# Will this change to a Trainium2 kernel pass its check?

The kernel runs 3 model parts in a row (starcoder3, gmlpb, pe) on the 8 cores of one Trainium2 chip. It is written with Tile and Bass and kept as a source tree under src/, which a build step joins into one file. The check builds it, runs it in the instruction-level simulator with the race detector on, and compares the outputs with a reference. The source before the change passes.

## The change

~~~diff
--- a/src/common/exchange.py
+++ b/src/common/exchange.py
@@ -1,4 +1,5 @@
 from src.common.clock import Count
+from src.common.kit import ALU
 ALL = [list(range(8))]
 LANES = 6
 class Exchange:
@@ -6,15 +7,33 @@
         self.tc, self.pool, self.n = tc, pool, 0
         self.lanes = [Count(tc, f"sent{i}") for i in range(LANES)]
         self.last = [None] * LANES
+    def _lane(self):
+        i = self.n % LANES
+        self.n += 1
+        self.pool.wait(self.last[i])
+        return i, self.lanes[i]
     def _send(self, name, out, in_, after, sizes, **form):
         arrived = Count(self.tc, "x_" + name)
-        lane = self.lanes[self.n % LANES]
-        self.pool.wait(self.last[self.n % LANES], *after)
         barrier = {} if self.n else dict(bir_kernel_barrier=ALL)
+        i, lane = self._lane()
+        self.pool.wait(*after)
         self.pool.e.remote_dma_broadcast_einops(out, in_, arrived.sem, lane.sem, sizes=sizes or None, **form, **barrier)
-        self.last[self.n % LANES] = self.read = lane.expect(self.pool.e.remote_dma_broadcast_local_sem_inc)
-        self.n += 1
+        self.last[i] = self.read = lane.expect(self.pool.e.remote_dma_broadcast_local_sem_inc)
         return arrived.expect(16)
+    def signal(self, name, after=()):
+        arrived = Count(self.tc, "x_" + name)
+        i, lane = self._lane()
+        self.pool.wait(*after)
+        ins = self.pool.e.remote_sem_update_broadcast(arrived.sem, lane.sem).ins
+        self.last[i] = lane.expect(ins.local_sem_inc())
+        return arrived.expect(ins.remote_sem_inc())
+    def pull(self, name, out, in_, pattern, ready, **sizes):
+        read = Count(self.tc, "x_" + name)
+        i, lane = self._lane()
+        self.pool.wait(ready)
+        ins = self.pool.e.remote_dma_broadcast_einops(out, in_, read.sem, lane.sem, reduce=pattern, op=ALU.add, sizes=sizes or None).ins
+        self.last[i] = lane.expect(self.pool.e.remote_dma_broadcast_local_sem_inc)
+        return self.last[i], read.expect(ins.remote_sem_inc())
     def gather(self, name, out, in_, pattern, after=(), **sizes):
         return self._send(name, out, in_, after, sizes, repeat=pattern)
     def scatter(self, name, out, in_, pattern, after=(), **sizes):
--- a/src/gmlp/enter.py
+++ b/src/gmlp/enter.py
@@ -5,7 +5,7 @@
 from src.gmlp.config import N, P
 def norm_in(s, b, x, ready, ring):
     dve, pe, sm = s.dve, s.pe, s.gsm
-    dve.wait(ready)
+    dve.wait(*ready)
     dve.wait(dve.mark(dve.e.bn_stats(sm[:P, 0:6], x)))
     dve.wait(dve.mark(dve.e.bn_aggr(sm[:P, 6:8], sm[:P, 0:6])))
     norm.rsqrt1(s, sm[:P, 7:8], sm[:P, 8:9], sm[:P, 9:10], sm[:P, 10:11])
@@ -25,7 +25,7 @@
     rows, ones = s.bin_rows[b], s.c["ones"]
     for j in range(3):
         i, ps = ring.take(pe)
-        pe.wait(s.m["ghT"], s.m["win", b][0], s.m["win", b][2], s.m["bin", b])
+        pe.wait(s.m["ghT"], s.m["win", b], s.m["bin", b])
         for k in range(4):
             for h in (0, 1):
                 c = h * 1536 + j * 512
--- a/src/gmlp/gate.py
+++ b/src/gmlp/gate.py
@@ -46,7 +46,7 @@
     copied = act.mark(act.e.copy(s.gpT, half(ps)[:, :768].rearrange("p (k t) -> p k t", k=12)))
     ring.give(i, copied)
     i, ps = ring.take(pe)
-    pe.wait(s.m["wout", b][0], s.m["wout", b][6], s.m["bout"])
+    pe.wait(s.m["wout", b], s.m["bout"])
     pe.e.matmul(ps[:P, :], lhsT=s.c["ones"][96:97, :P], rhs=s.bout_rows[b], start=True, stop=False)
     pe.wait(copied)
     for k in range(12):
--- a/src/gmlp/order.py
+++ b/src/gmlp/order.py
@@ -3,30 +3,35 @@
 from src.star.order import fill
 def run(s):
     ring, big = s.banks.ring(1, 2), s.banks.ring(3, 4)
-    x, ready = s.y0[:64, :512], s.m["y0", 0]
+    x, ready = s.y0[:64, :512], [s.m["y0", 0, 0]]
     for b in (0, 1):
         if b == 0:
-            pos.turn(s, 0, ring, s.act)
-            plan.load_block1(s, [*s.m["got", 0], (s.pe, s.pe.n)])
+            plan.load_block1(s, [(s.pe, s.pe.n)])
         enter.norm_in(s, b, x, ready, ring)
         fill(s, 2)
         enter.project(s, b, big)
         if b == 0:
             win0_over = (s.pe, s.pe.n)
-        fill(s, 1)
+            pos.turn(s, 0, ring, s.act)
+            plan.load_pos1(s)
+            fill(s, 1)
+        else:
+            fill(s, 3)
         enter.send_side(s, b)
-        fill(s, 3)
+        fill(s, 2)
         gate.mix(s, b, big)
         if b == 0:
             pos.turn(s, 1, ring, s.act)
-        fill(s, 2)
+            fill(s, 1)
+        else:
+            fill(s, 2)
         if b == 0:
             plan.load_wout1(s, [s.m["gate"]])
         out = (s.gX, s.y1)[b]
-        ready = gate.leave(s, b, ring, x, out)
+        ready = [gate.leave(s, b, ring, x, out)]
         if b == 0:
             eplan.load(s, [win0_over, (s.pe, s.pe.n)])
         x = out
-    gate.send(s, ready)
+    gate.send(s, ready[0])
     s.m["block1_over"] = [(s.pe, s.pe.n), (s.dve, s.dve.n), (s.act, s.act.n)]
 
--- a/src/gmlp/plan.py
+++ b/src/gmlp/plan.py
@@ -8,7 +8,7 @@
     d = region(s, "D")
     s.wpos_raw = d.take("wpos_raw", [128, 4, 512])
     old = region(s, "G", s.xown_byte)
-    s.posT = [d.take("posT0", [128, 4, 512]), old.take("posT1", [128, 4, 512])]
+    s.posT = [old.take(f"posT{b}", [128, 4, 512]) for b in (0, 1)]
     s.gX = d.take("gX", [64, 512], F32)
     s.gxn, s.ghT = d.take("gxn", [64, 512]), d.take("ghT", [128, 4, 64])
     s.uv = d.take("uv", [128, 1536])
@@ -28,15 +28,16 @@
     s.m["bout"] = [st.load(s.bout_rows[b], ins[N + f"b_out{b}"].unsqueeze(0)) for b in (0, 1)]
 def _rows(s, out, b):
     return [s.stream.load(out[32 * i : 32 * i + 1, :], b[i * 1024 : (i + 1) * 1024].unsqueeze(0)) for i in range(3)]
-def load_second(s, up_over):
+def load_second(s, up_over, quiet):
     st, ins = s.stream, s.ins
-    s.m["wpos", 0] = st.load(s.wpos_raw, rows(ins[N + "w_pos0"]), up_over)
+    s.m["wpos", 0] = st.load(s.wpos_raw, rows(ins[N + "w_pos0"]), [*up_over, *quiet])
     s.m["gsbs"] = []
     for b in (0, 1):
         s.m["gsbs"] += [st.load(s.gs[b], ins[N + f"g_s{b}"].partition_broadcast(128)), st.load(s.bs[b], ins[N + f"b_s{b}"].partition_broadcast(128))]
 def load_block1(s, after):
     s.m["win", 1] = s.stream.slices(s.win[1], rows(s.ins[N + "w_in1"]), 1, after)
     s.m["bin", 1] = _rows(s, s.rows_c, s.ins[N + "b_in1"])
+def load_pos1(s):
     s.m["wpos", 1] = s.stream.load(s.wpos_raw, rows(s.ins[N + "w_pos1"]), s.m["pos_turned", 0])
 def load_wout1(s, after):
     s.m["wout", 1] = s.stream.slices(s.wout[1], rows(s.ins[N + "w_out1"]), 6, after)
--- a/src/gmlp/pos.py
+++ b/src/gmlp/pos.py
@@ -9,7 +9,7 @@
             last = pe.e.transpose(half(ps)[:, r * 128 : (r + 1) * 128], s.wpos_raw[:, p, r * 128 : (r + 1) * 128], s.c["ident"])
         done = pe.mark(last)
         reads.append(done)
-        clock.wait(done, *([s.m["residual_sent"]] if b else []))
+        clock.wait(done, s.m["residual_sent"], s.m["h_read"])
         out, src = s.posT[b][:, :, p * 128 : (p + 1) * 128], half(ps)[:, :512].rearrange("p (r q) -> p r q", r=4)
         mark = clock.mark(clock.e.copy(out, src) if clock is s.act else clock.e.tensor_copy(out, src))
         ring.give(i, mark)
--- a/src/pe/attend.py
+++ b/src/pe/attend.py
@@ -9,7 +9,7 @@
     s.m["es", u] = (b, ps, pe.mark(last))
 def soften(s, u, ring):
     b, ps, mark = s.m["es", u]
-    s.m["ep", u] = softmax.rows(s, b, ps, T, mark, ring, s.e_soft, s.pool)
+    s.m["ep", u] = softmax.rows(s, b, ps, T, mark, ring, s.e_soft, s.dve)
 def turn(s, u, ring):
     h, t = UNITS[u]
     clock = s.dve if u % 2 else s.act
@@ -31,5 +31,5 @@
     s.m["emix", h] = s.dve.mark(s.dve.e.tensor_copy(s.emix[hs, :], ps[hs, :T]))
     ring.give(b, s.m["emix", h])
 def send(s):
-    s.m["emixall"] = s.exchange.gather("emix", s.emixall, s.emix, "R p t -> S p R t", [s.m["emix", h] for h in (0, 1)])
+    s.m["emixall"] = s.exchange.gather("emix", s.emixall, s.emix, "R p t -> S p R t", [*(s.m["emix", h] for h in (0, 1)), *s.m["down_over"]])
 
--- a/src/pe/order.py
+++ b/src/pe/order.py
@@ -1,11 +1,12 @@
 from src.common import consts
 from src.pe import attend, enter, mlp, out, plan, qkv
+from src.star import down
 from src.star.order import fill
 def run(s):
     B = s.banks.ring
     consts.build_late(s)
     qkv.tables(s, B(1, 2))
-    fill(s, 3)
+    fill(s, 4)
     enter.own_columns(s, s.pid["pool"])
     enter.normalise(s, [B(i) for i in (1, 2, 3, 4)])
     big, small = B(1, 2), B(3, 4)
@@ -13,7 +14,7 @@
         qkv.evacuate(s, n, qkv.block(s, n, big), big, small)
     qkv.turn_v(s, small)
     fill(s, 99)
-    s.m["down_over"] = [(s.pe, s.pe.n), (s.act, s.act.n), (s.dve, s.dve.n), s.exchange.read]
+    s.m["down_over"] = down.over(s)
     plan.load_last(s, s.m["down_over"])
     sr, tr, mr = B(0, 1, 2), B(3, 4), B(5)
     for u in range(8):
--- a/src/pe/plan.py
+++ b/src/pe/plan.py
@@ -26,9 +26,10 @@
     g = region(s, "G", 2304, 4864)
     s.ecos, s.esin = g.take("ecos", [128, T]), g.take("esin", [128, T])
     s.eraw = [g.take(f"eraw{i}", [128, TILES, 32]) for i in range(2)]
-    q = region(s, "G", s.xown_byte + 4096, s.q_byte)
-    s.ewide = Ring([q.take("ewide0", [128, TILES, 128])])
-    s.e_rope = [Ring([q.take(f"erope_{n}{i}", [128, T]) for i in range(2)]) for n in "sab"]
+    q = region(s, "G", s.xown_byte, s.xown_byte + 4096)
+    r = region(s, "G", s.xown_byte + 8192, s.q_byte)
+    s.ewide = Ring([r.take("ewide0", [128, TILES, 128])])
+    s.e_rope = [Ring([x.take(f"erope_{n}{i}", [128, T]) for i in range(2)]) for n, x in zip("sab", (q, q, r))]
     s.est, s.egot_st, s.etot = q.take("est", [128, TILES, 2], F32), q.take("egot_st", [128, 8, TILES, 2], F32), q.take("etot", [128, TILES, 2], F32)
     s.esmall, s.eln = q.take("esmall", [128, 3, TILES], F32), q.take("eln", [128, TILES, 8], F32)
 def load_early(s, after):
--- a/src/star/attend.py
+++ b/src/star/attend.py
@@ -29,12 +29,12 @@
 def soften(s, u, ring):
     b, ps, n, mark = s.m["s", u]
     if u == 0:
-        for e in (s.dve, s.act, s.pool):
+        for e in (s.dve, s.act):
             e.wait(s.m["rows_gone"])
-    s.m["p", u] = softmax.rows(s, b, ps, n, mark, ring, s.soft, s.pool)
+    s.m["p", u] = softmax.rows(s, b, ps, n, mark, ring, s.soft, s.dve)
 def turn(s, u, ring):
     t, h = UNITS[u]
-    clock = s.dve if u % 2 else s.act
+    clock = s.dve if u % 2 and t < 3 else s.act
     if h == 0:
         s.pT_now, s.m["pT"] = s.pT.open(), []
     i, pT, credit = s.pT_now
--- a/src/star/down.py
+++ b/src/star/down.py
@@ -1,29 +1,31 @@
 from src.common.clock import Ring
-from src.common.fold import fold
-from src.common.kit import rows
+from src.common.kit import ALU, rows
 from src.common.plan import region
 from src.star.config import N, CHUNKS, TILES, D
 def place(s):
     s.wd = region(s, "B").take("wd", [128, 6, D])
     e = region(s, "E")
-    s.part = Ring([e.take(f"part{i}", [128, TILES, 512]) for i in range(2)])
-    s.got = [e.take(f"got{i}", [128, 8, 512]) for i in range(2)]
+    s.part = Ring([e.take(f"part{i}", [128, TILES, 512]) for i in range(3)])
+    s.red = Ring([e.take(f"red{i}", [80, 512]) for i in range(2)])
     s.rows_a, s.rows_b = e.take("rows_a", [128, 1024]), e.take("rows_b", [128, 1024])
+    s.bd80 = e.take("bd80", [80, D])
     s.y0 = region(s, "C").take("y0", [80, D])
     s.all0 = [s.nc.dram_tensor(f"all0_{j}", [640, 512], s.y0.dtype) for j in range(6)]
 def load(s, after):
-    b = s.ins[N + "b_down"]
-    s.m["rows_a"] = [s.stream.load(s.rows_a[32 * i : 32 * i + 1, :], b[i * 1024 : (i + 1) * 1024].unsqueeze(0), after) for i in range(3)]
+    s.m["bd80"] = s.stream.load(s.bd80, s.ins[N + "b_down"].partition_broadcast(80), after)
     s.m["wd"] = s.stream.slices(s.wd, rows(s.ins[N + "w_down"]), 1)
 def send_residual(s):
     s.m["x2s"] = s.exchange.scatter("x2", s.x2s, s.x2, "R (S p) i f -> S (i p) R f", [s.m["x2", t] for t in range(TILES)])
     s.m["residual_sent"] = s.exchange.read
+def add_bias(s):
+    x = s.x2s.rearrange("p R f -> p (R f)")
+    s.dve.wait(s.m["x2s"], s.m["bd80"])
+    s.m["x2b"] = s.dve.mark(s.dve.e.tensor_tensor(x, x, s.bd80, ALU.add))
 def open_block(s, j):
     i, slot, credit = s.part.open()
-    if j < 2:
+    if j < 3:
         credit = [*credit, *s.m["mixall_read"]]
     s.m["part", j] = (i, slot, credit)
-    s.m["got", j] = []
 def partial(s, j, t, ring, clock):
     pe = s.pe
     _, slot, credit = s.m["part", j]
@@ -38,24 +40,28 @@
     out = slot[:, t]
     s.m["partial", j, t] = clock.mark(clock.e.copy(out, ps) if clock is s.act else clock.e.tensor_copy(out, ps))
     ring.give(b, s.m["partial", j, t])
-def send(s, j, t0, n):
-    i, slot, _ = s.m["part", j]
-    ready = [s.m["partial", j, t] for t in range(t0, t0 + n)]
-    out = s.got[j % 2][16 * t0 : 16 * (t0 + n)]
-    mark = s.exchange.scatter(f"dn{j}_{t0}", out, slot[:, t0 : t0 + n], "R (S p) i f -> S (i p) R f", [*ready, s.m.get(("summed", j - 1))])
-    s.m["got", j].append(mark)
-    s.part.give(i, s.exchange.read)
-def own(s, j, first, last, ring):
-    row = slice(32 * (j // 2), 32 * (j // 2) + 1)
-    js = slice(j * 512, (j + 1) * 512)
-    bias = (s.c["ones"][row, :last], s.rows_a[row, 512 * (j % 2) : 512 * (j % 2) + 512], s.m["rows_a"])
-    res = (s.c["ident"][:last, :last], s.x2s.rearrange("p R f -> p (R f)")[:last, js], s.m["x2s"])
-    b, ps, mark = fold(s, s.got[j % 2], last, s.m["got", j], ring, [bias, res])
-    s.m["summed", j] = mark
-    s.act.wait(mark, s.m["mixall_read"])
-    s.m["y0", j] = s.act.mark(s.act.e.copy(s.y0[first:last, js], ps[first:last]))
-    ring.give(b, s.m["y0", j])
+def signal(s, j, t0, n):
+    s.m["ready", j, t0] = s.exchange.signal(f"rdy{j}_{t0}", [s.m["partial", j, t] for t in range(t0, t0 + n)])
+def pull(s, j, t0, n):
+    if t0 == 0:
+        s.m["red", j] = s.red.open()
+    i, red, credit = s.m["red", j]
+    slot, part, _ = s.m["part", j]
+    s.pool.wait(*credit, *s.m["mixall_read"])
+    done, read = s.exchange.pull(f"dn{j}_{t0}", red[16 * t0 : 16 * (t0 + n)], part[:, t0 : t0 + n], "R (S p) i f -> S (i p) f", s.m["ready", j, t0])
+    s.m["sum", j, t0] = done
+    s.part.give(slot, read)
+def own(s, j, t0, n):
+    i, red, _ = s.m["red", j]
+    p, js = slice(16 * t0, 16 * (t0 + n)), slice(j * 512, (j + 1) * 512)
+    s.dve.wait(*(m for k, m in s.m.items() if k[:2] == ("sum", j)), s.m["x2b"])
+    x = s.x2s.rearrange("p R f -> p (R f)")
+    s.m["y0", j, t0] = s.dve.mark(s.dve.e.tensor_tensor(s.y0[p, js], red[p], x[p, js], ALU.add))
+    s.red.give(i, s.m["y0", j, t0])
 def send_rows(s, j):
-    out = s.all0[j][:, :]
-    s.m["all0", j] = s.exchange.gather(f"y0_{j}", out, s.y0[:, j * 512 : (j + 1) * 512], "R (i p) f -> S (i R p) f", [s.m["y0", j]], p=16)
+    ready = [s.m[k] for k in s.m if k[:2] == ("y0", j)]
+    s.m["all0", j] = s.exchange.gather(f"y0_{j}", s.all0[j][:, :], s.y0[:, j * 512 : (j + 1) * 512], "R (i p) f -> S (i R p) f", ready, p=16)
+def over(s):
+    reads = [m for c in s.part.credit for m in c]
+    return [(s.pe, s.pe.n), (s.act, s.act.n), (s.dve, s.dve.n), s.exchange.read, *reads]
 
--- a/src/star/first.py
+++ b/src/star/first.py
@@ -10,11 +10,14 @@
     s.xn = Ring([f.take(f"xn{i}", [128, 1024]) for i in range(3)])
     s.wq, s.wk, s.wv = (b.take(n, [128, 24, w]) for n, w in (("wq", 384), ("wk", 128), ("wv", 128)))
     s.hT = (d.take("hTa", [128, 24, 384]), d.take("hTb", [128, 24, 256]))
-    s.ln_junk = region(s, "D", 18432).take("ln_junk", [128, D])
-    s.ln_small = s.early.take("ln_small", [128, TILES, 44], F32)
+    s.x80 = region(s, "D", 18432).take("x80", [80, D])
+    s.ln_small = s.early.take("ln_small", [80, 48], F32)
+    s.ln_all = s.early.take("ln_all", [128, TILES, 2], F32)
 def load_first(s):
     s.m["x"], s.x_read = {}, {}
     s.m["wq"], s.m["wk"], s.m["wv"] = [], [], []
+    x = s.ins[N + "x"]
+    s.m["x80"] = [s.stream.load(s.x80[16 * i : 16 * i + 16, :], x[s.ds(s.pid["sp"] * 16 + 128 * i, 16), :]) for i in range(TILES)]
     for t in range(3):
         _load_x(s, t)
     for g in (0, 1):
@@ -30,34 +33,26 @@
         s.m[n] += [s.stream.load(w[:, k], rows(s.ins[N + "w_" + n[1]])[:, k])] * 6
 def _load_x(s, t):
     s.m["x"][t] = s.stream.load(s.x.slots[t % 3], s.ins[N + "x"][t * 128 : (t + 1) * 128, :], s.x_read.get(t - 3, ()))
-def stats(s, t):
-    dve, act, x, sm = s.dve, s.act, s.x.slots[t % 3], s.ln_small[:, t]
-    dve.wait(s.m["x"][t])
+def stats(s):
+    dve, act, sm = s.dve, s.act, s.ln_small
+    dve.wait(s.m["x80"])
     for k in range(6):
-        if k == 3 and t == 1:
-            finish(s, 0)
-        last = dve.e.bn_stats(sm[:, 6 * k : 6 * k + 6], x[:, k * 512 : (k + 1) * 512])
-    dve.wait(dve.mark(last))
+        last = dve.e.bn_stats(sm[:, 6 * k : 6 * k + 6], s.x80[:, k * 512 : (k + 1) * 512])
+    s.m["x80_read"] = dve.mark(last)
+    dve.wait(s.m["x80_read"])
     mv = dve.mark(dve.e.bn_aggr(sm[:, 36:38], sm[:, 0:36].rearrange("p (a b) -> p a b", b=6)))
     act.wait(mv, s.m["eps"])
-    s.m["ln_sd", t] = act.mark(act.e.activation(sm[:, 38:39], sm[:, 37:38], ACT.Sqrt, bias=s.eps, scale=1.0))
-def stats_on_act(s, t):
-    dve, act, x, sm = s.dve, s.act, s.x.slots[t % 3], s.ln_small[:, t]
-    act.wait(s.m["x"][t])
-    act.wait(act.mark(act.e.activation(s.ln_junk, x, ACT.Copy, accum_out=sm[:, 40:41])))
-    s.m["ln_junk"] = act.mark(act.e.activation(s.ln_junk, x, ACT.Square, accum_out=sm[:, 41:42]))
-    dve.wait(s.m["ln_junk"])
-    dve.wait(dve.mark(dve.e.tensor_scalar(sm[:, 36:38], sm[:, 40:42], 1.0 / D, None, ALU.mult)))
-    mv = dve.mark(dve.e.scalar_tensor_tensor(sm[:, 42:43], sm[:, 36:37], sm[:, 36:37], sm[:, 37:38], ALU.mult, ALU.subtract))
-    act.wait(mv, s.m["eps"])
-    s.m["ln_sd", t] = act.mark(act.e.activation(sm[:, 38:39], sm[:, 42:43], ACT.Sqrt, bias=s.eps, scale=-1.0))
+    sd = act.mark(act.e.activation(sm[:, 38:39], sm[:, 37:38], ACT.Sqrt, bias=s.eps[:80], scale=1.0))
+    dve.wait(sd)
+    ready = dve.mark(dve.e.reciprocal(sm[:, 37:38], sm[:, 38:39]))
+    s.m["ln_all"] = s.exchange.gather("ln", s.ln_all, sm[:, 36:38], "R (i p) c -> S (R p) i c", [ready], p=16)
+    s.m["ln_read"] = s.exchange.read
 def finish(s, t):
-    dve, x, sm = s.dve, s.x.slots[t % 3], s.ln_small[:, t]
-    dve.wait(s.m["ln_sd", t])
-    dve.wait(dve.mark(dve.e.reciprocal(sm[:, 39:40], sm[:, 38:39])))
+    dve, x = s.dve, s.x.slots[t % 3]
+    dve.wait(s.m["ln_all"], s.m["x"][t])
     for piece in range(3):
         i, xn = s.xn.take(dve)
-        mark = dve.mark(dve.e.tensor_scalar(xn, x[:, piece * 1024 : (piece + 1) * 1024], sm[:, 36:37], sm[:, 39:40], ALU.subtract, ALU.mult))
+        mark = dve.mark(dve.e.tensor_scalar(xn, x[:, piece * 1024 : (piece + 1) * 1024], s.ln_all[:, t, 0:1], s.ln_all[:, t, 1:2], ALU.subtract, ALU.mult))
         _turn(s, t, piece, i, xn, mark)
     s.x_read[t] = [mark]
 def _turn(s, t, piece, i, xn, ready):
@@ -69,7 +64,7 @@
     s.xn.give(i, done)
     p, c = (0, t) if t < 3 else (1, t - 3)
     out = s.hT[p][:, piece * 8 : piece * 8 + 8, c * 128 : (c + 1) * 128]
-    s.act.wait(done, s.m["ln_junk"] if p else None)
+    s.act.wait(done, s.m["x80_read"])
     copied = s.act.mark(s.act.e.copy(out, half(ps).rearrange("p (k t) -> p k t", k=8)))
     s.turn_ring.give(b, copied)
     s.m["raw", p, piece, c] = copied
--- a/src/star/norm2.py
+++ b/src/star/norm2.py
@@ -37,4 +37,5 @@
     c, (f, _) = next((i, x) for i, x in enumerate(CHUNKS) if x[0] <= t < x[0] + x[1])
     out = s.h2[c][:, :, :, (t - f) * 128 : (t - f + 1) * 128]
     s.m["h2", t] = s.exchange.gather(f"h{t}", out, s.hown[t], "R p h t -> S p R h t", [mark])
+    s.m["h_read"] = [*s.m.get("h_read", []), s.exchange.read]
 
--- a/src/star/order.py
+++ b/src/star/order.py
@@ -12,29 +12,24 @@
     s.turn_ring = B(5, 6, 7)
     for raw, o in zip(s.raw_tables, (s.cos, s.sin)):
         s.m["tables"] = rope.table(s, raw, s.m["tables_raw"], 5, 64, True, s.wide, s.turn_ring, o)
-    first.stats(s, 0)
-    first.stats(s, 1)
+    first.stats(s)
     vectors.turn(s, s.turn_ring)
     qkv.scale_bias(s)
-    first.stats_on_act(s, 2)
-    first.finish(s, 1)
-    first.finish(s, 2)
+    for t in range(3):
+        first.finish(s, t)
     first.load_rest(s)
     first.gain(s, 0)
     accs = [B(j).take(s.pe) for j in range(5)]
     for k in range(24):
         qkv.chunk(s, 0, k, accs)
         if k == 3:
-            first.stats(s, 3)
-        if k == 7:
             first.finish(s, 3)
-            first.stats(s, 4)
-        if k == 15:
+        if k == 9:
             first.finish(s, 4)
     s.m["rows_gone"] = [(s.dve, s.dve.n), (s.pe, s.pe.n)]
     first.gain(s, 1, 4)
     out.load(s, s.pid["sp"])
-    up.load(s, [s.m["tables"], *s.m["rows_gone"], (s.act, s.act.n)])
+    up.load(s, [s.m["tables"], s.m["ln_read"], *s.m["rows_gone"], (s.act, s.act.n)])
     for j in range(5):
         qkv.evacuate(s, 0, j, *accs[j], B(j))
         if j != 1:
@@ -72,10 +67,9 @@
     B = s.banks.ring
     wo, small = B(0, 1), B(0, 1)
     for t in range(5):
-        out.tile(s, t, wo)
+        for _ in out.tile(s, t, wo):
+            next(s.attention, None)
         norm2.send_stats(s, t)
-        for _ in range(3):
-            next(s.attention, None)
         if t:
             norm2.normalise(s, t - 1, small)
             norm2.send(s, t - 1, small)
@@ -91,41 +85,50 @@
     quiet = [s.m["h2", 4]]
     down.load(s, [*quiet, *s.m["mixall_read"], *(s.m["acc", 1, j] for j in range(5))])
     gplan.load_first(s, attention_over)
+    down.add_bias(s)
     for m in range(6):
         up.block(s, 1, m, ring)
     s.down_ring = B(5, 6, 7, 0)
     down.open_block(s, 0)
     for t in range(3):
         down.partial(s, 0, t, s.down_ring, (s.dve, s.act)[t % 2])
-    down.send(s, 0, 0, 3)
+    down.signal(s, 0, 0, 3)
     for m in range(6):
         up.block(s, 2, m, ring)
+        if m == 1:
+            down.pull(s, 0, 0, 3)
     up_over = [(s.pe, s.pe.n), (s.act, s.act.n)]
-    gplan.load_second(s, up_over)
+    down.partial(s, 0, 3, s.down_ring, s.dve)
+    down.signal(s, 0, 3, 1)
+    down.pull(s, 0, 3, 1)
+    gplan.load_second(s, up_over, [s.m["sum", 0, 3]])
     eplan.load_early(s, up_over)
-    down.partial(s, 0, 3, s.down_ring, s.dve)
-    down.send(s, 0, 3, 1)
-    down.own(s, 0, 0, 64, s.down_ring)
+    down.own(s, 0, 0, 4)
     s.bulk = _bulk(s)
 def _bulk(s):
-    ring, clocks = s.down_ring, (s.act, s.dve)
-    ready = s.m["y0", 0]
+    ring = s.down_ring
     down.partial(s, 0, 4, ring, s.act)
-    down.send(s, 0, 4, 1)
+    down.signal(s, 0, 4, 1)
     yield
+    down.open_block(s, 1)
     for j in range(1, 6):
-        down.open_block(s, j)
         for t in range(5):
-            down.partial(s, j, t, ring, clocks[(t + j) % 2])
+            down.partial(s, j, t, ring, s.dve if t == 2 else s.act)
             yield
-        down.own(s, j - 1, 64 if j == 1 else 0, 80, ring)
-        down.send(s, j, 0, 5)
-        yield
-        down.send_rows(s, j - 1)
-        yield
-    down.own(s, 5, 0, 80, ring)
+            if t == 0:
+                _collect(s, j - 1)
+            if t == 2:
+                down.own(s, j - 1, 4 if j == 1 else 0, 1 if j == 1 else 5)
+                down.send_rows(s, j - 1)
+        down.signal(s, j, 0, 5)
+        if j < 5:
+            down.open_block(s, j + 1)
+    _collect(s, 5)
     yield
+    down.own(s, 5, 0, 5)
     down.send_rows(s, 5)
+def _collect(s, j):
+    down.pull(s, j, *((4, 1) if j == 0 else (0, 5)))
 def fill(s, n):
     for _ in range(n):
         next(s.bulk, None)
--- a/src/star/out.py
+++ b/src/star/out.py
@@ -25,6 +25,8 @@
     for k in range(24):
         pe.wait(s.m["wo"][k])
         last = pe.e.matmul(ps[:, :384], lhsT=s.mixall[t][:, k // 3, k % 3], rhs=s.wo[:, k], start=False, stop=k == 23)
+        if k % 8 == 7 and k < 23:
+            yield
     done = pe.mark(last)
     st = s.norm_st[:, t]
     dve.wait(done, s.m["xown"])
@@ -32,4 +34,5 @@
     ring.give(b, x2)
     act.wait(x2, s.m.get(("x2", t - 1)))
     s.m["x2", t] = act.mark(act.e.activation(s.junk, s.x2[:, t], ACT.Square, accum_out=st[:, 1:2]))
+    yield
 
~~~

## Review

The change rewrites the exchange, the down projection, the first normalisation and the placement of several tiles. Every wait in the change goes through the clocks. How do Count.expect, mark and Ring credit work, and does a Ring entry keep all credits or only the last?

~~~text
$ cat -n src/common/clock.py | sed -n '1,41p'
1	class Count:
2	    def __init__(self, tc, name):
3	        self.name, self.sem, self.n = name, tc.alloc_semaphore(name), 0
4	    def add(self, ins, by=1):
5	        ins.then_inc(self.sem, by)
6	        return self.expect(by)
7	    def expect(self, by):
8	        self.n += by
9	        return (self, self.n)
10	class Clock(Count):
11	    def __init__(self, tc, engine, name):
12	        super().__init__(tc, name)
13	        self.e, self.seen = engine, {}
14	    def wait(self, *marks):
15	        for mark in marks:
16	            if mark is None:
17	                continue
18	            if isinstance(mark, list):
19	                self.wait(*mark)
20	                continue
21	            count, n = mark
22	            if self.seen.get(count.name, 0) < n:
23	                self.e.wait_ge(count.sem, n)
24	                self.seen[count.name] = n
25	    def mark(self, ins):
26	        return self.add(ins)
27	class Ring:
28	    def __init__(self, slots):
29	        self.slots, self.credit, self.n = slots, [[] for _ in slots], 0
30	    def take(self, clock):
31	        i, slot, marks = self.open()
32	        clock.wait(*marks)
33	        return i, slot
34	    def open(self):
35	        i = self.n % len(self.slots)
36	        self.n += 1
37	        marks, self.credit[i] = self.credit[i], None
38	        assert marks is not None, "the slot's last readers come later in the program"
39	        return i, self.slots[i], marks
40	    def give(self, i, *marks):
41	        self.credit[i] = [*(self.credit[i] or []), *marks]
~~~

Which calls of src/star/order.py stand before and after the changed ones?

~~~text
$ cat -n src/star/order.py | sed -n '1,80p'
1	from src.common import consts, rope, vectors
2	from src.common.clock import Count
3	from src.gmlp import plan as gplan
4	from src.pe import plan as eplan
5	from src.star import attend, down, first, norm2, out, qkv, up
6	from src.star.config import N
7	def front(s):
8	    B = s.banks.ring
9	    _small_loads(s)
10	    first.load_first(s)
11	    consts.build(s)
12	    s.turn_ring = B(5, 6, 7)
13	    for raw, o in zip(s.raw_tables, (s.cos, s.sin)):
14	        s.m["tables"] = rope.table(s, raw, s.m["tables_raw"], 5, 64, True, s.wide, s.turn_ring, o)
15	    first.stats(s, 0)
16	    first.stats(s, 1)
17	    vectors.turn(s, s.turn_ring)
18	    qkv.scale_bias(s)
19	    first.stats_on_act(s, 2)
20	    first.finish(s, 1)
21	    first.finish(s, 2)
22	    first.load_rest(s)
23	    first.gain(s, 0)
24	    accs = [B(j).take(s.pe) for j in range(5)]
25	    for k in range(24):
26	        qkv.chunk(s, 0, k, accs)
27	        if k == 3:
28	            first.stats(s, 3)
29	        if k == 7:
30	            first.finish(s, 3)
31	            first.stats(s, 4)
32	        if k == 15:
33	            first.finish(s, 4)
34	    s.m["rows_gone"] = [(s.dve, s.dve.n), (s.pe, s.pe.n)]
35	    first.gain(s, 1, 4)
36	    out.load(s, s.pid["sp"])
37	    up.load(s, [s.m["tables"], *s.m["rows_gone"], (s.act, s.act.n)])
38	    for j in range(5):
39	        qkv.evacuate(s, 0, j, *accs[j], B(j))
40	        if j != 1:
41	            qkv.rotate(s, 0, j, s.turn_ring)
42	    qkv.turn_v(s, (0, 1, 2), s.turn_ring)
43	    s.score_ring, s.flip_ring, s.mix_ring = B(2, 3, 4), B(5, 6), B(7)
44	    accs, units = B(0, 1), _units(s)
45	    for j in range(5):
46	        acc = qkv.block(s, 1, j, accs)
47	        qkv.evacuate(s, 1, j, *acc, accs)
48	        if j != 1:
49	            qkv.rotate(s, 1, j, s.flip_ring)
50	        for _ in range(2 if j < 4 else 1):
51	            next(units)
52	    qkv.turn_v(s, (3, 4), s.flip_ring)
53	    s.attention = units
54	def _small_loads(s):
55	    s.m["eps"] = s.dve.mark(s.dve.e.memset(s.eps, 1e-5))
56	    raw = Count(s.tc, "tables_raw")
57	    for t, n in zip(s.raw_tables, ("cos", "sin")):
58	        s.m["tables_raw"] = raw.add(s.act.e.dma_start(out=t, in_=s.ins[N + n].rearrange("(t p) w -> p t w", p=128)), 16)
59	    vectors.load(s)
60	def _units(s):
61	    for u in range(17):
62	        if u < 15:
63	            attend.scores(s, u, s.score_ring)
64	            attend.soften(s, u, s.score_ring)
65	        if u >= 2:
66	            attend.turn(s, u - 2, s.flip_ring)
67	            if (u - 2) % 3 == 2:
68	                attend.product(s, (u - 2) // 3, s.mix_ring)
69	                attend.send(s, (u - 2) // 3)
70	        yield
71	def back(s):
72	    B = s.banks.ring
73	    wo, small = B(0, 1), B(0, 1)
74	    for t in range(5):
75	        out.tile(s, t, wo)
76	        norm2.send_stats(s, t)
77	        for _ in range(3):
78	            next(s.attention, None)
79	        if t:
80	            norm2.normalise(s, t - 1, small)
~~~

Ring.open hands over the credits of a slot and Ring.give adds to them, and a Clock skips a wait whose count it has seen. Lines 1-80 of src/star/order.py show the old sequence up to the output phase. What follows from line 81 on, and where do the old sends and sums stand?

~~~text
$ cat -n src/star/order.py | sed -n '71,131p'
71	def back(s):
72	    B = s.banks.ring
73	    wo, small = B(0, 1), B(0, 1)
74	    for t in range(5):
75	        out.tile(s, t, wo)
76	        norm2.send_stats(s, t)
77	        for _ in range(3):
78	            next(s.attention, None)
79	        if t:
80	            norm2.normalise(s, t - 1, small)
81	            norm2.send(s, t - 1, small)
82	    s.m["mixall_read"] = [(s.pe, s.pe.n)]
83	    attention_over = [(s.pe, s.pe.n), (s.dve, s.dve.n), (s.act, s.act.n), (s.pool, s.pool.n), *s.m["mix_read"]]
84	    ring = B(2, 3, 4)
85	    up.block(s, 0, 0, ring)
86	    norm2.normalise(s, 4, small)
87	    norm2.send(s, 4, small)
88	    for m in range(1, 6):
89	        up.block(s, 0, m, ring)
90	    down.send_residual(s)
91	    quiet = [s.m["h2", 4]]
92	    down.load(s, [*quiet, *s.m["mixall_read"], *(s.m["acc", 1, j] for j in range(5))])
93	    gplan.load_first(s, attention_over)
94	    for m in range(6):
95	        up.block(s, 1, m, ring)
96	    s.down_ring = B(5, 6, 7, 0)
97	    down.open_block(s, 0)
98	    for t in range(3):
99	        down.partial(s, 0, t, s.down_ring, (s.dve, s.act)[t % 2])
100	    down.send(s, 0, 0, 3)
101	    for m in range(6):
102	        up.block(s, 2, m, ring)
103	    up_over = [(s.pe, s.pe.n), (s.act, s.act.n)]
104	    gplan.load_second(s, up_over)
105	    eplan.load_early(s, up_over)
106	    down.partial(s, 0, 3, s.down_ring, s.dve)
107	    down.send(s, 0, 3, 1)
108	    down.own(s, 0, 0, 64, s.down_ring)
109	    s.bulk = _bulk(s)
110	def _bulk(s):
111	    ring, clocks = s.down_ring, (s.act, s.dve)
112	    ready = s.m["y0", 0]
113	    down.partial(s, 0, 4, ring, s.act)
114	    down.send(s, 0, 4, 1)
115	    yield
116	    for j in range(1, 6):
117	        down.open_block(s, j)
118	        for t in range(5):
119	            down.partial(s, j, t, ring, clocks[(t + j) % 2])
120	            yield
121	        down.own(s, j - 1, 64 if j == 1 else 0, 80, ring)
122	        down.send(s, j, 0, 5)
123	        yield
124	        down.send_rows(s, j - 1)
125	        yield
126	    down.own(s, 5, 0, 80, ring)
127	    yield
128	    down.send_rows(s, 5)
129	def fill(s, n):
130	    for _ in range(n):
131	        next(s.bulk, None)
~~~

The sequence of the star phase is known. The change moves posT0 from D into region G, re-places e_rope and ewide within G, and adds red, part2, bd80 and x80. Which limits do the lines of src/common/plan.py give to the regions?

~~~text
$ grep -rnE . src/common/plan.py
1:from src.common.arena import Region
2:from src.common.kit import KB
3:SPANS = {
4:    "G": (0, 30),
5:    "A": (30, 66),
6:    "B": (66, 102),
7:    "C": (102, 120),
8:    "D": (120, 150),
9:    "E": (150, 180),
10:    "F": (180, 206),
11:}
12:def region(s, span, first=0, last=None):
13:    a, b = SPANS[span]
14:    return Region(s.arena, a * KB + first, a * KB + last if last else b * KB)
~~~

The spans are G 0-30, A 30-66, B 66-102, C 102-120, D 120-150, E 150-180 and F 180-206 KB. Which tiles do the star files take, and in which region does each lie?

~~~text
$ grep -rnE 'region\(|take\((f?"|n)|^(T|TILES|D|CHUNKS|UNITS|N|P) ?=|^[A-Z, ]+ = ' src/star
src/star/down.py:7:    s.wd = region(s, "B").take("wd", [128, 6, D])
src/star/down.py:8:    e = region(s, "E")
src/star/down.py:9:    s.part = Ring([e.take(f"part{i}", [128, TILES, 512]) for i in range(2)])
src/star/down.py:10:    s.got = [e.take(f"got{i}", [128, 8, 512]) for i in range(2)]
src/star/down.py:11:    s.rows_a, s.rows_b = e.take("rows_a", [128, 1024]), e.take("rows_b", [128, 1024])
src/star/down.py:12:    s.y0 = region(s, "C").take("y0", [80, D])
src/star/first.py:8:    f, b, d = region(s, "F"), region(s, "B"), region(s, "D")
src/star/first.py:9:    s.x = Ring([f.take(f"xin{i}", [128, D]) for i in range(3)])
src/star/first.py:10:    s.xn = Ring([f.take(f"xn{i}", [128, 1024]) for i in range(3)])
src/star/first.py:11:    s.wq, s.wk, s.wv = (b.take(n, [128, 24, w]) for n, w in (("wq", 384), ("wk", 128), ("wv", 128)))
src/star/first.py:12:    s.hT = (d.take("hTa", [128, 24, 384]), d.take("hTb", [128, 24, 256]))
src/star/first.py:13:    s.ln_junk = region(s, "D", 18432).take("ln_junk", [128, D])
src/star/first.py:14:    s.ln_small = s.early.take("ln_small", [128, TILES, 44], F32)
src/star/config.py:1:N = "starcoder3_"
src/star/config.py:2:T, D = 640, 3072
src/star/config.py:3:TILES = 5
src/star/config.py:4:SCALE = 0.088388348
src/star/config.py:5:A, B = (0, 384), (384, 256)
src/star/config.py:6:PASSES = (A, B)
src/star/config.py:7:CHUNKS = ((0, 1), (1, 2), (3, 2))
src/star/norm2.py:9:    t = region(s, "G", 2304, 2304 + 2560)
src/star/norm2.py:10:    s.norm_st = t.take("norm_st", [128, TILES, 2], F32)
src/star/norm2.py:11:    s.norm_got = [t.take(f"norm_got{i}", [128, 8, 2], F32) for i in range(TILES)]
src/star/norm2.py:12:    s.norm_c = [t.take(f"norm_c{i}", [128, 6], F32) for i in range(TILES)]
src/star/norm2.py:13:    s.hn = Ring([t.take(f"hn{i}", [128, 384]) for i in range(2)])
src/star/norm2.py:14:    s.hown = [s.g.take(f"hown{i}", [128, 3, 128]) for i in range(TILES)]
src/star/norm2.py:15:    d = region(s, "D")
src/star/norm2.py:16:    s.h2 = [d.take(f"h2_{c}", [128, 8, 3, n * 128]) for c, (_, n) in enumerate(CHUNKS)]
src/star/order.py:8:    B = s.banks.ring
src/star/order.py:72:    B = s.banks.ring
src/star/up.py:6:    s.wu = region(s, "A").take("wu", [128, 24, 768])
src/star/up.py:7:    q = region(s, "G", s.q_byte)
src/star/up.py:8:    s.hid = q.take("hid", [128, 6, T])
src/star/attend.py:5:UNITS = [(t, h) for t in range(TILES) for h in range(3)]
src/star/attend.py:7:    f = region(s, "F")
src/star/attend.py:9:    s.pT = Ring([f.take(f"pT{i}", [128, 4, 3, 128]) for i in range(2)])
src/star/attend.py:10:    s.mix = [f.take(f"mix{t}", [128, 3, 128]) for t in range(TILES)]
src/star/attend.py:11:    e = region(s, "E")
src/star/attend.py:12:    s.mixall = [e.take(f"mixall{t}", [128, 8, 3, 128]) for t in range(TILES)]
src/star/qkv.py:8:BLOCKS = [("wk", 0, "b_k", 1.0), ("wv", 0, "b_v", 1.0), ("wq", 0, "b_q", SCALE), ("wq", 1, "b_q", SCALE), ("wq", 2, "b_q", SCALE)]
(51 lines in all)
~~~

The gmlp placements are needed too. posT0 moves out of D into G at xown_byte. What do the gmlp plan and its loads place, and which waits guard each load?

~~~text
$ cat -n src/gmlp/plan.py | sed -n '1,42p'
1	from src.common.kit import BF, F32, rows
2	from src.common.plan import region
3	from src.gmlp.config import N
4	def place(s):
5	    f, c, a = region(s, "F"), region(s, "C", 6144), region(s, "A")
6	    s.win = [f.take("win0", [128, 4, 3072]), a.take("win1", [128, 4, 3072])]
7	    s.wout = [c.take("wout0", [128, 12, 512]), a.take("wout1", [128, 12, 512])]
8	    d = region(s, "D")
9	    s.wpos_raw = d.take("wpos_raw", [128, 4, 512])
10	    old = region(s, "G", s.xown_byte)
11	    s.posT = [d.take("posT0", [128, 4, 512]), old.take("posT1", [128, 4, 512])]
12	    s.gX = d.take("gX", [64, 512], F32)
13	    s.gxn, s.ghT = d.take("gxn", [64, 512]), d.take("ghT", [128, 4, 64])
14	    s.uv = d.take("uv", [128, 1536])
15	    s.sv, s.mixed = d.take("sv", [128, 4, 192]), d.take("mixed", [128, 4, 192])
16	    s.gate, s.gpT = d.take("gate", [64, 8, 192]), d.take("gpT", [128, 12, 64])
17	    s.gs = [d.take(f"gs{b}", [128, 192]) for b in (0, 1)]
18	    s.bs = [d.take(f"bs{b}", [128, 192]) for b in (0, 1)]
19	    s.rows_c = d.take("rows_c", [128, 1024])
20	    s.y1 = d.take("y1", [64, 512])
21	    s.gsm = d.take("gsm", [128, 48], F32)
22	    s.bin_rows, s.bout_rows = [s.rows_b, s.rows_c], [s.rows_a[96:97, :512], s.rows_a[96:97, 512:]]
23	def load_first(s, after):
24	    st, ins = s.stream, s.ins
25	    s.m["win", 0] = st.slices(s.win[0], rows(ins[N + "w_in0"]), 1, after)
26	    s.m["wout", 0] = st.slices(s.wout[0], rows(ins[N + "w_out0"]), 6)
27	    s.m["bin", 0] = _rows(s, s.rows_b, ins[N + "b_in0"])
28	    s.m["bout"] = [st.load(s.bout_rows[b], ins[N + f"b_out{b}"].unsqueeze(0)) for b in (0, 1)]
29	def _rows(s, out, b):
30	    return [s.stream.load(out[32 * i : 32 * i + 1, :], b[i * 1024 : (i + 1) * 1024].unsqueeze(0)) for i in range(3)]
31	def load_second(s, up_over):
32	    st, ins = s.stream, s.ins
33	    s.m["wpos", 0] = st.load(s.wpos_raw, rows(ins[N + "w_pos0"]), up_over)
34	    s.m["gsbs"] = []
35	    for b in (0, 1):
36	        s.m["gsbs"] += [st.load(s.gs[b], ins[N + f"g_s{b}"].partition_broadcast(128)), st.load(s.bs[b], ins[N + f"b_s{b}"].partition_broadcast(128))]
37	def load_block1(s, after):
38	    s.m["win", 1] = s.stream.slices(s.win[1], rows(s.ins[N + "w_in1"]), 1, after)
39	    s.m["bin", 1] = _rows(s, s.rows_c, s.ins[N + "b_in1"])
40	    s.m["wpos", 1] = s.stream.load(s.wpos_raw, rows(s.ins[N + "w_pos1"]), s.m["pos_turned", 0])
41	def load_wout1(s, after):
42	    s.m["wout", 1] = s.stream.slices(s.wout[1], rows(s.ins[N + "w_out1"]), 6, after)
~~~

The gmlp plan gives its tiles of D and G. Still open are the bytes of x2 and xown and the tile function that becomes a generator. What do the present lines of src/star/out.py place and wait for?

~~~text
$ cat -n src/star/out.py | sed -n '1,34p'
1	from concourse import bass
2	from src.common.kit import ALU, ACT, rows
3	from src.common.plan import region
4	from src.star.config import N, TILES
5	def place(s):
6	    c, g = region(s, "C"), s.g
7	    s.wo = c.take("wo", [128, 24, 384])
8	    s.xown_byte = g.at_ - g.first
9	    s.xown = g.take("xown", [128, TILES, 384])
10	    s.x2 = g.take("x2", [128, TILES, 384])
11	    tail = region(s, "F", 24 * 1024)
12	    s.bo = tail.take("bo", [1, 384])
13	    s.junk = tail.take("junk", [128, 384])
14	def load(s, pid):
15	    st, x = s.stream, s.ins[N + "x"].rearrange("(t p) n -> p t n", p=128)
16	    s.m["xown"] = st.load(s.xown, x[:, :, bass.ds(pid * 384, 384)])
17	    s.m["bo"] = st.load(s.bo, s.ins[N + "b_o"].unsqueeze(0))
18	    s.m["wo"] = st.slices(s.wo, rows(s.ins[N + "w_o"]), 12)
19	def tile(s, t, ring):
20	    pe, dve, act = s.pe, s.dve, s.act
21	    b, ps = ring.take(pe)
22	    pe.wait(s.m["bo"], s.m["ones"])
23	    pe.e.matmul(ps[:, :384], lhsT=s.c["ones"][:1, :], rhs=s.bo, start=True, stop=False)
24	    pe.wait(s.m["mixall", t])
25	    for k in range(24):
26	        pe.wait(s.m["wo"][k])
27	        last = pe.e.matmul(ps[:, :384], lhsT=s.mixall[t][:, k // 3, k % 3], rhs=s.wo[:, k], start=False, stop=k == 23)
28	    done = pe.mark(last)
29	    st = s.norm_st[:, t]
30	    dve.wait(done, s.m["xown"])
31	    x2 = dve.mark(dve.e.scalar_tensor_tensor(s.x2[:, t], ps[:, :384], 1.0, s.xown[:, t], ALU.mult, ALU.add, accum_out=st[:, 0:1]))
32	    ring.give(b, x2)
33	    act.wait(x2, s.m.get(("x2", t - 1)))
34	    s.m["x2", t] = act.mark(act.e.activation(s.junk, s.x2[:, t], ACT.Square, accum_out=st[:, 1:2]))
~~~

xown, x2 and hown follow one another in G with 3840 bytes for xown. The pull uses reduce and op. Uses of reduce in the libraries would show which count guards the sum and which the source. Which lines use or describe it?

~~~text
$ grep -rnE 'reduce=("|pattern|f"|``|a |None is)|local_sem.*(read|landed|write|reduc)|``reduce|with ``local_sem|reduce=`' lib/concourse
(library or docs, not printed)
~~~

The soften change moves work from pool to dve. In src/common/softmax.py, which engine does each step, and does another step still run on pool without the removed wait for rows_gone?

~~~text
$ cat -n src/common/softmax.py | sed -n '1,40p'
1	from src.common.banks import half
2	from src.common.clock import Ring
3	from src.common.kit import BF, F32, ALU, ACT, AX
4	class Rings:
5	    def __init__(self, region, name, width):
6	        self.e = Ring([region.take(f"{name}_e{i}", [128, width]) for i in range(3)])
7	        self.p = Ring([region.take(f"{name}_p{i}", [128, width]) for i in range(3)])
8	        self.c = Ring([region.take(f"{name}_c{i}", [128, 8], F32) for i in range(4)])
9	def rings(region, name, width):
10	    return Rings(region, name, width)
11	def rows(s, b, ps, n, scored, ring, r, last):
12	    dve, act = s.dve, s.act
13	    ci, c = r.c.take(dve)
14	    dve.wait(scored)
15	    m = dve.mark(dve.e.tensor_reduce(c[:, 0:1], ps[:, :n], AX.X, ALU.max, negate=True))
16	    ei, e = r.e.take(act)
17	    act.wait(m)
18	    ex = act.mark(act.e.activation(e[:, :n], ps[:, :n], ACT.Exp, bias=c[:, 0:1], scale=1.0, accum_out=c[:, 1:2]))
19	    ring.give(b, ex)
20	    dve.wait(ex)
21	    inv = dve.mark(dve.e.reciprocal(c[:, 2:3], c[:, 1:2]))
22	    pi, p = r.p.take(last)
23	    last.wait(inv)
24	    done = last.mark(last.e.tensor_scalar(p[:, :n], e[:, :n], c[:, 2:3], None, ALU.mult))
25	    r.e.give(ei, done)
26	    r.c.give(ci, done)
27	    return pi, p, done
28	def turn(s, pi, p, ready, nb, out, ring, clock, r):
29	    b, ps = ring.take(s.pe)
30	    s.pe.wait(ready, s.m["ident"])
31	    for k in range(nb):
32	        last = s.pe.e.transpose(half(ps)[:, k * 128 : (k + 1) * 128], p[:, k * 128 : (k + 1) * 128], s.c["ident"])
33	    done = s.pe.mark(last)
34	    r.p.give(pi, done)
35	    clock.wait(done)
36	    src = half(ps)[:, : nb * 128].rearrange("p (b t) -> p b t", t=128)
37	    ins = clock.e.copy(out, src) if clock is s.act else clock.e.tensor_copy(out, src)
38	    mark = clock.mark(ins)
39	    ring.give(b, mark)
40	    return mark
~~~

Softmax writes its rows with the engine given as last, now dve, which still waits rows_gone; its p slots are credited by PE. The grep on lib/concourse pointed to tile.py lines 647-652 and 738-743 on reduce and local_sem. What do lines 647-652 say about when the sum and the source are free?

~~~text
$ cat -n lib/concourse/tile.py | sed -n '630,700p'
(library or docs, not printed)
~~~

For a reduce broadcast sent with local_sem= inside a tc.collective, lib/concourse/tile.py takes the end of the write from the local slot alone. The pull, a direct call on pool, likewise takes its local count for the sum. The pe phase places e_rope and ewide over posT0 and hown, and the plan's loads matter for tiles written early. In src/pe/plan.py, which A, E and G tiles are placed and which loads wait for down_over?

~~~text
$ cat -n src/pe/plan.py | sed -n '1,44p'
1	from src.common import softmax
2	from src.common.clock import Ring
3	from src.common.kit import F32, rows
4	from src.common.plan import region
5	from src.pe.config import N, T, D, TILES
6	def place(s):
7	    f, a, c, e = region(s, "F"), region(s, "A"), region(s, "C", 6144), region(s, "E")
8	    s.ew = {n: f.take("e" + n, [128, k, m]) for n, k, m in (("w_k", 8, 128), ("w_q", 8, 128), ("w_v", 8, 128), ("w_o", 8, 128), ("w_up", 8, 512), ("w_down", 4, D))}
9	    s.all1 = c.take("all1", [128, 4, 512])
10	    s.emixall = c.take("emixall", [128, 8, T])
11	    s.els = c.take("els", [128, 128])
12	    s.ehT, s.eh2, s.ex2s = a.take("ehT", [128, 8, T]), a.take("eh2", [128, 8, T]), a.take("ex2s", [48, 8, 128])
13	    s.eq, s.ek, s.evT = (a.take(n, [128, T]) for n in ("eq", "ek", "evT"))
14	    s.ev = a.take("ev", [128, TILES, 128])
15	    s.exn = Ring([a.take(f"exn{i}", [128, 512]) for i in range(2)])
16	    s.epT = Ring([a.take(f"epT{i}", [128, TILES, T]) for i in range(2)])
17	    s.e_soft = softmax.rings(a, "esm", T)
18	    s.emix, s.ehown = a.take("emix", [128, T]), a.take("ehown", [128, T])
19	    s.ex2, s.exown = a.take("ex2", [128, TILES, 128]), a.take("exown", [128, TILES, 128])
20	    s.ehid = a.take("ehid", [128, 4, T])
21	    s.ehn = Ring([a.take(f"ehn{i}", [128, 128]) for i in range(2)])
22	    s.ejunk = a.take("ejunk", [128, 128])
23	    s.epart, s.egot = e.take("epart", [128, TILES, D]), e.take("egot", [128, 8, D])
24	    s.y2, s.elm = e.take("y2", [48, D]), e.take("elm", [48, D])
25	    s.all2 = region(s, "B", 30720).take("all2", [128, TILES, D])
26	    g = region(s, "G", 2304, 4864)
27	    s.ecos, s.esin = g.take("ecos", [128, T]), g.take("esin", [128, T])
28	    s.eraw = [g.take(f"eraw{i}", [128, TILES, 32]) for i in range(2)]
29	    q = region(s, "G", s.xown_byte + 4096, s.q_byte)
30	    s.ewide = Ring([q.take("ewide0", [128, TILES, 128])])
31	    s.e_rope = [Ring([q.take(f"erope_{n}{i}", [128, T]) for i in range(2)]) for n in "sab"]
32	    s.est, s.egot_st, s.etot = q.take("est", [128, TILES, 2], F32), q.take("egot_st", [128, 8, TILES, 2], F32), q.take("etot", [128, TILES, 2], F32)
33	    s.esmall, s.eln = q.take("esmall", [128, 3, TILES], F32), q.take("eln", [128, TILES, 8], F32)
34	def load_early(s, after):
35	    st, ins = s.stream, s.ins
36	    s.m["etab"] = [st.load(r, ins[N + n].rearrange("(t p) w -> p t w", p=128), after) for n, r in zip(("cos", "sin"), s.eraw)]
37	    s.m["ebo"] = st.load(s.rows_c[96:97, :128], ins[N + "b_o"].unsqueeze(0))
38	    s.m["ebd"] = st.load(s.rows_b[96:97, :], ins[N + "b_down"].unsqueeze(0))
39	def load(s, after):
40	    for n in s.ew:
41	        s.m["e", n] = s.stream.slices(s.ew[n], rows(s.ins[N + n]), 8, after)
42	    s.m["els"] = s.stream.load(s.els, s.ins[N + "ls_a"].partition_broadcast(128))
43	def load_last(s, down_over):
44	    s.m["elm"] = s.stream.load(s.elm, s.ins[N + "ls_m"].partition_broadcast(48), down_over)
~~~

The pe plan places epart and egot in E, where the star phase has its row tiles. Where do x2s, rows_a and rows_b stand in src/, and who writes or reads them?

~~~text
$ grep -rnE 'x2s|rows_[ab]\b|s\.ds|def ds|self\.ds|ewide|"etab"|ehown\b|e_rope|def table|slot.*wide|wide\.|s\.m\["(got|ln_)|hid\b.*take|soften|last\.e|\["(q|k|v|qk)"\]' src
src/pe/mlp.py:37:        bias = (s.c["ones"][96:97, :48], s.rows_b[96:97, js], s.m["ebd"])
src/pe/mlp.py:39:        dve.wait(mark, s.m["elm"], s.m["ex2s"], *s.m["down_over"])
src/pe/mlp.py:43:        marks.append(dve.mark(dve.e.tensor_tensor(s.y2[:, js], s.y2[:, js], s.ex2s.rearrange("p R f -> p (R f)")[:, js], ALU.add)))
src/pe/order.py:22:            attend.soften(s, u, sr)
src/pe/plan.py:12:    s.ehT, s.eh2, s.ex2s = a.take("ehT", [128, 8, T]), a.take("eh2", [128, 8, T]), a.take("ex2s", [48, 8, 128])
src/pe/plan.py:18:    s.emix, s.ehown = a.take("emix", [128, T]), a.take("ehown", [128, T])
src/pe/plan.py:20:    s.ehid = a.take("ehid", [128, 4, T])
src/pe/plan.py:30:    s.ewide = Ring([q.take("ewide0", [128, TILES, 128])])
src/pe/plan.py:31:    s.e_rope = [Ring([q.take(f"erope_{n}{i}", [128, T]) for i in range(2)]) for n in "sab"]
src/pe/plan.py:36:    s.m["etab"] = [st.load(r, ins[N + n].rearrange("(t p) w -> p t w", p=128), after) for n, r in zip(("cos", "sin"), s.eraw)]
src/pe/plan.py:38:    s.m["ebd"] = st.load(s.rows_b[96:97, :], ins[N + "b_down"].unsqueeze(0))
src/pe/enter.py:7:    from_ = s.all1[:, 0:TILES, s.ds((pid % 4) * 128, 128)]
src/pe/attend.py:10:def soften(s, u, ring):
src/pe/qkv.py:6:def tables(s, ring):
src/pe/qkv.py:8:        s.m["etables"] = rope.table(s, raw, s.m["etab"], TILES, 32, False, s.ewide, ring, out)
src/pe/qkv.py:26:    slot, q = s.e_rope[0].take(dve)
src/pe/qkv.py:30:    done = rope.apply(s, s.c["rot_pair"], s.m["rot_pair"], q, mark, s.ecos, s.esin, s.m["etables"], out, rot_ring, s.e_rope[1:])
src/pe/qkv.py:31:    s.e_rope[0].give(slot, done)
src/pe/out.py:28:    s.m["ex2s"] = s.exchange.scatter("ex2", s.ex2s, s.ex2, "R (S p) i f -> S (i p) R f", [s.m["ex2", t] for t in range(TILES)])
src/pe/out.py:40:    mark = dve.mark(dve.e.tensor_scalar(s.ehown, half(ps)[:, :T], col(s, N + "g_m"), col(s, N + "b_m"), ALU.mult, ALU.add))
src/pe/out.py:42:    s.m["eh2"] = s.exchange.gather("eh", s.eh2, s.ehown, "R p t -> S p R t", [mark])
src/common/state.py:18:        self.ds = bass.ds
src/common/rope.py:3:def table(s, raw, loaded, tiles, width, twice, wide, ring, out):
src/common/rope.py:5:    i, w = wide.take(dve)
src/common/rope.py:19:    wide.give(i, done)
src/common/softmax.py:24:    done = last.mark(last.e.tensor_scalar(p[:, :n], e[:, :n], c[:, 2:3], None, ALU.mult))
src/gmlp/order.py:10:            plan.load_block1(s, [*s.m["got", 0], (s.pe, s.pe.n)])
src/gmlp/plan.py:22:    s.bin_rows, s.bout_rows = [s.rows_b, s.rows_c], [s.rows_a[96:97, :512], s.rows_a[96:97, 512:]]
src/gmlp/plan.py:27:    s.m["bin", 0] = _rows(s, s.rows_b, ins[N + "b_in0"])
src/star/down.py:11:    s.rows_a, s.rows_b = e.take("rows_a", [128, 1024]), e.take("rows_b", [128, 1024])
src/star/down.py:16:    s.m["rows_a"] = [s.stream.load(s.rows_a[32 * i : 32 * i + 1, :], b[i * 1024 : (i + 1) * 1024].unsqueeze(0), after) for i in range(3)]
src/star/down.py:19:    s.m["x2s"] = s.exchange.scatter("x2", s.x2s, s.x2, "R (S p) i f -> S (i p) R f", [s.m["x2", t] for t in range(TILES)])
src/star/down.py:26:    s.m["got", j] = []
src/star/down.py:46:    s.m["got", j].append(mark)
src/star/down.py:51:    bias = (s.c["ones"][row, :last], s.rows_a[row, 512 * (j % 2) : 512 * (j % 2) + 512], s.m["rows_a"])
src/star/down.py:52:    res = (s.c["ident"][:last, :last], s.x2s.rearrange("p R f -> p (R f)")[:last, js], s.m["x2s"])
src/star/down.py:53:    b, ps, mark = fold(s, s.got[j % 2], last, s.m["got", j], ring, [bias, res])
src/star/first.py:43:    s.m["ln_sd", t] = act.mark(act.e.activation(sm[:, 38:39], sm[:, 37:38], ACT.Sqrt, bias=s.eps, scale=1.0))
src/star/first.py:48:    s.m["ln_junk"] = act.mark(act.e.activation(s.ln_junk, x, ACT.Square, accum_out=sm[:, 41:42]))
src/star/first.py:49:    dve.wait(s.m["ln_junk"])
(48 lines in all)
~~~

The grep was cut at 40 lines, so the placement of x2s was not shown, though it gave the late reader of rows_b in src/pe/mlp.py line 37. Does the check of the changed kernel pass?

## Verdict

1. The change replaces scatter and fold by signal and pull with DMA addition, shares the first normalisation between cores, moves the last softmax step (the scaling by the reciprocal) from pool to dve, and moves posT0, e_rope and E tiles.
2. Pull: pool waits for the ready count, raised after the partials. own waits for the local count, which lib/concourse/tile.py names as the end of the write for a reduce broadcast sent with local_sem= inside a tc.collective; that it holds for this direct call is likely. Part slots wait for the other count. down.over passes the last credits to the emix gather, so epart likely follows them.
3. Shared G bytes: xown, x2 and hown take 3840 bytes each. posT0 fills the 4096 bytes from xown_byte on, and posT1 ends at xown_byte+8192. pos.turn now waits residual_sent and h_read, which covers x2 and hown.
4. E: bd80 ends at 27648 of 30720. bd80 follows mixall_read; part and red wait for it. rows_b (19456-21504) now lies in egot's columns, but row 96 is read late while the 48-row exchange likely fills rows 0-47. src/pe/mlp.py's send was not read: open, weighed as safe.
5. x80 shares hTb; act waits x80_read before copying. up.load waits ln_read.
6. Softmax: dve waits rows_gone, and p slots wait for PE.
7. Order: the waits read name work emitted earlier in the same program, so no cycle was found. Attention keeps three steps per tile on banks 2-7, output on 0-1.
8. Open: increment values, x2s placement, bf16 rounding of the sum. Weightiest risk is item 4; it likely comes out safe.

Forecast: passes.

## The check

~~~text
tile_stack_starcoder3_gmlpb_pe.py: 39 modules, 1522 lines
Relative error of output 0 in the simulator: 5.114e-03
Relative error of output 1 in the simulator: 7.613e-03
Relative error of output 2 in the simulator: 8.299e-03
1 passed
~~~

## What the pass rests on

The check passed, with a largest relative error of 8.299e-03 on output 2, so the changed kernel holds in the simulator. The pass does not tell which wait carries it. What does the check report when a pull no longer waits for the ready count of the partial tiles on the peers?

Exchange.pull waits on pool for the ready count, which the signals of the cores raise after their partial tiles are written. This wait orders dve and act writes of part on every peer before the DMA engines of this core read them for the sum. Without it the pull may read a part slot on a peer while that peer still writes it, or before it writes it. The kernel should fail with a data race on a part tile between a partial write and the remote read.

~~~diff
--- a/src/common/exchange.py
+++ b/src/common/exchange.py
@@ -30,7 +30,6 @@
     def pull(self, name, out, in_, pattern, ready, **sizes):
         read = Count(self.tc, "x_" + name)
         i, lane = self._lane()
-        self.pool.wait(ready)
         ins = self.pool.e.remote_dma_broadcast_einops(out, in_, read.sem, lane.sem, reduce=pattern, op=ALU.add, sizes=sizes or None).ins
         self.last[i] = lane.expect(self.pool.e.remote_dma_broadcast_local_sem_inc)
         return self.last[i], read.expect(ins.remote_sem_inc())
~~~

The build should pass; the run likely ends in a RaceCondition on a part tile between a dve or act write and the reducing read, or, less likely, in the check on conflicting bytes of part.

~~~text
tile_stack_starcoder3_gmlpb_pe.py: 39 modules, 1521 lines
E   concourse.bass_interp.WorkerRaceCondition: Worker process crashed during simulation: 1 (exit code 1), 2 (exit code 1), 3 (exit code 1), 4 (exit code 1), 6 (exit code 1), 7 (exit code 1)
E   Worker 2 raised bass_rust.RaceCondition: Multi-core race on timed_kernel/part0_192: prior op issued by core 3, current op issued by core 1 (detected on core 1)
E   WRITE(timed_kernel/part0_192) without proper synchronization with prior op READ(timed_kernel/part0_192) that updates x_dn0_0 to 8, but this WRITE only waited on x_dn0_0 >= 0.
E   Prior Instruction I-2243 :  PL RemoteDMABroadcastHostgenTriggerAnt wait:S[sent0]>=48 out=[dt.bfloat16@timed_kernel/red0_195_set:[[512, 48], [1, 512]]] in=[dt.bfloat16@timed_kernel/part0_192_set:[[2560, 128], [1, 1536]]] contiguous_bytes=1024 remote_sem=142 remote_sem_name=x_dn0_0 local_sem_update=SyncUpdate(sync_type='semaphore', id=116, ant_name='sent0', update_mode='sem-add-imm', update_value=16, update_reg=None) src_stride_d=4194304 src_stride_i=262144 src_stride_j=1024 dst_stride_s=0 dst_stride_i=262144 dst_stride_j=4194304 dim_i=16 dim_j=3 dst_shared=False cce=1 cce_dtype=6 replica_group_size=8 port_peer_only=False  layer=timed_kernel
E   Current Instruction I-2164 : DVE TensorCopy wait:S[pe]>=96 out=[dt.bfloat16@timed_kernel/part0_192_set:[[2560, 128], [1, 512]]] in=[dt.float32@bank5_set:[[512, 128], [1, 512]]]  update:S[dve]++1 layer=timed_kernel
E   Prior READ AP: PhysicalAccessPattern(ap=[[2560, 1], [512, 3], [2560, 16], [1, 512]], offset=122880, dtype=dt.bfloat16, dynamic_ap_info=None, memref='timed_kernel/part0_192', memsetref='timed_kernel/part0_192_set', shape_register=None, bass_ap=None)
E   Current WRITE AP: PhysicalAccessPattern(ap=[[2560, 128], [1, 512]], offset=0, dtype=dt.bfloat16, dynamic_ap_info=None, memref='timed_kernel/part0_192', memsetref='timed_kernel/part0_192_set', shape_register=None, bass_ap=None)
E   Shadow view of prior READ:1169
E   Shadow view of current WRITE:1186
E   Prior Instruction Traceback:
E     File "test_sim_stack_starcoder3_gmlpb_pe.py", line 1161, in test_tile_stack_starcoder3_gmlpb_pe
E       _rtest()
E     File "test_sim_stack_starcoder3_gmlpb_pe.py", line 867, in test_tile_stack_starcoder3_gmlpb_pe
E       _ret = tile_stack_starcoder3_gmlpb_pe_kernel(tc, ins, outs)
E     File "src/main.py:18, in tile_stack_starcoder3_gmlpb_pe_kernel
E       schedule__run(tc, {k: whole(v) for k, v in ins.items()}, [whole(o) for o in outs])
E     File "src/schedule.py:23, in schedule__run
E       star_order__back(s)
E     File "src/star/order.py:99, in star_order__back
E       star_down__pull(s, 0, 0, 3)
E     File "src/star/down.py:51, in star_down__pull
E       done, read = s.exchange.pull(f"dn{j}_{t0}", red[16 * t0 : 16 * (t0 + n)], part[:, t0 : t0 + n], "R (S p) i f -> S (i p) f", s.m["ready", j, t0])
E     File "src/common/exchange.py:33, in pull
E       ins = self.pool.e.remote_dma_broadcast_einops(out, in_, read.sem, lane.sem, reduce=pattern, op=common_kit__ALU.add, sizes=sizes or None).ins
E     File "concourse/bass.py", line 830, in remote_dma_broadcast_einops
E   Current Instruction Traceback:
E     File "test_sim_stack_starcoder3_gmlpb_pe.py", line 1161, in test_tile_stack_starcoder3_gmlpb_pe
E       _rtest()
E     File "test_sim_stack_starcoder3_gmlpb_pe.py", line 867, in test_tile_stack_starcoder3_gmlpb_pe
E       _ret = tile_stack_starcoder3_gmlpb_pe_kernel(tc, ins, outs)
E     File "src/main.py:18, in tile_stack_starcoder3_gmlpb_pe_kernel
E       schedule__run(tc, {k: whole(v) for k, v in ins.items()}, [whole(o) for o in outs])
E     File "src/schedule.py:23, in schedule__run
E       star_order__back(s)
E     File "src/star/order.py:94, in star_order__back
E       star_down__partial(s, 0, t, s.down_ring, (s.dve, s.act)[t % 2])
E     File "src/star/down.py:41, in star_down__partial
E       s.m["partial", j, t] = clock.mark(clock.e.copy(out, ps) if clock is s.act else clock.e.tensor_copy(out, ps))
E   caused by RuntimeError: in instruction I-2164: OpDebugInfo(OpDebugInfoData { op_name: None, tensorizer_id: None, filename: Some("tile_stack_starcoder3_gmlpb_pe.py"), lineno: Some(558), bass_funcname: Some("star_down__partial"), kernel_name: Some("test_tile_stack_starcoder3_gmlpb_pe:timed_kernel"), 
E   (The other workers' errors are in this exception's `raised`, and on stderr.)
1 failed
~~~

## Why

Exchange.signal in src/common/exchange.py waits on pool for this core's partial writes before it raises the rdy semaphore on the cores. Exchange.pull waits on pool for that count before its transfer adds the peers' part tiles into red. The changed kernel passed. With that one wait removed, the run ended in a RaceCondition on part0: core 3's reducing read, which updates x_dn0_0, was the prior operation, and a DVE partial write on core 1 was not ordered with it. The runs isolate this wait, not h_read, x80_read, the new tile places or the part credits. In these runs, transfers reading part tiles held where they followed a wait covering the writes of those tiles on the cores that own them, and failed where that wait was missing.

Read before the verdict: src/common/clock.py:1-41, src/star/order.py:1-80, src/star/order.py:71-131, src/gmlp/plan.py:1-42, src/star/out.py:1-34, src/common/softmax.py:1-40, lib/concourse/tile.py:630-700, src/pe/plan.py:1-44.
